# Will this change to a Trainium2 kernel pass its check?

The kernel runs 3 model parts in a row (fastc, vitl, phimoe) on the 8 cores of one Trainium2 chip. It is written with Tile and Bass and kept as a source tree under src/, which a build step joins into one file. The check builds it, runs it in the instruction-level simulator with the race detector on, and compares the outputs with a reference. The source before the change passes.

## The change

~~~diff
--- a/src/fastc/config.py
+++ b/src/fastc/config.py
@@ -12,6 +12,9 @@
 SCALE = 0.125
 W_F1UP = Weight("w_f1up", "fastc_w_f1up", D, HID, "cols", 4)
 W_F1DOWN = Weight("w_f1down", "fastc_w_f1down", HID, D, "rows", 4)
+W_Q = Weight("w_q", "fastc_w_q", D, D)
+W_K = Weight("w_k", "fastc_w_k", D, D)
+W_V = Weight("w_v", "fastc_w_v", D, D)
 W_O = Weight("w_o", "fastc_w_o", D, D)
 W_PW1 = Weight("w_pw1", "fastc_w_pw1", D, 2 * D)
 W_PW2 = Weight("w_pw2", "fastc_w_pw2", D, D)
@@ -19,15 +22,6 @@
 W_F2DOWN = Weight("w_f2down", "fastc_w_f2down", HID, D, "rows", 4)
 FFN1 = dict(tag="f1", gain="g_f1", bias="b_f1", up=W_F1UP, b_up="b_f1up", down=W_F1DOWN, b_down="b_f1down", n=WIN)
 FFN2 = dict(tag="f2", gain="g_f2", bias="b_f2", up=W_F2UP, b_up="b_f2up", down=W_F2DOWN, n=OUT)
-EARLY = [("g_f1", 4), ("b_f1", 4), ("b_f1up", 16), ("b_f1down", 4), ("g_a", 4), ("b_a", 4), ("b_qk", 1)]
+EARLY = [("g_f1", 4), ("b_f1", 4), ("b_f1up", 16), ("b_f1down", 4), ("g_a", 4), ("b_a", 4), ("b_qk", 8)]
 LATE = [("b_o", 4), ("g_c", 4), ("b_c", 4), ("b_pw1", 8), ("taps", 36), ("g_dw", 4), ("b_dw", 4), ("b_pw2", 4), ("g_f2", 4), ("b_f2", 4), ("b_f2up", 16)]
-ALL8 = ("core_a", "core_b", "hbm")
-SHARDS = {
-    "fastc_w_q": (None, ALL8),
-    "fastc_w_k": (None, ALL8),
-    "fastc_w_v": (None, ALL8),
-    "fastc_b_q": (ALL8,),
-    "fastc_b_k": (ALL8,),
-    "fastc_b_v": (ALL8,),
-}
 
--- a/src/fastc/ffn.py
+++ b/src/fastc/ffn.py
@@ -25,7 +25,7 @@
     half, xh = k.tile("half_b"), k.tile("xh")
     for m in range(c.CH):
         nc.vector.tensor_scalar(half[:, m : m + 1], k.col(f["b_down"], m), 0.5, None, OP.mult)
-        nc.gpsimd.tensor_scalar(xh[:, m, :], x[:, m, :], half[:, m : m + 1], None, OP.add)
+        nc.vector.tensor_scalar(xh[:, m, :], x[:, m, :], half[:, m : m + 1], None, OP.add)
     ps = [banks.next() for _ in range(c.CH)]
     for j in range(c.HID // 128):
         for m in range(c.CH):
--- a/src/fastc/load.py
+++ b/src/fastc/load.py
@@ -20,7 +20,7 @@
     ])
 def vectors(k, group, names, engine):
     get = lambda n: [(0, 0, params.whole(k.src(f"fastc_{n}")))]
-    row = lambda n, col: (0, col, k.src(f"fastc_{n}").rearrange("(o p) -> o p", o=1))
+    row = lambda n, col: (0, col, k.src(f"fastc_{n}").rearrange("(h d) -> h d", d=c.HEAD))
     special = {"b_qk": [row("b_q", 0), row("b_k", c.HEAD)], "taps": [(0, 0, k.src("fastc_taps").rearrange("j (c p) -> (j c) p", p=128))]}
     params.load(k, group, names, {n: special[n] if n in special else get(n) for n, _ in names}, engine)
 def rows(k):
@@ -31,14 +31,11 @@
 def early_weights(k):
     c.W_F1UP.load(k, range(2, 4))
     c.W_F1DOWN.load(k)
-    w = k.tile("w_qkv")
-    parts = [(w[:, :, i * 64 : i * 64 + 64], k.src(f"fastc_w_{n}").rearrange("(c p) n -> p c n", p=128)) for i, n in enumerate("qkv")]
-    k.stream.load([w], parts)
-def middle_weights(k):
-    for weight in (c.W_O, c.W_PW1, c.W_PW2, c.W_F2UP):
+    for weight in (c.W_V, c.W_Q, c.W_K):
         weight.load(k)
-def last_weights(k):
-    c.W_F2DOWN.load(k)
+def late_weights(k):
+    for weight in (c.W_O, c.W_PW1, c.W_PW2, c.W_F2UP, c.W_F2DOWN):
+        weight.load(k)
 def turn_window(k, ring):
     nc, tok, x0 = k.nc, k.tile("x_tok"), k.tile("x0")
     n = c.HALF
--- a/src/fastc/plan.py
+++ b/src/fastc/plan.py
@@ -14,19 +14,22 @@
         Buf("h_f1", wide(c.WIN), BF16, "f1", "f1"),
         Buf("hid_f1", [P, c.HID // P, c.WIN], BF16, "f1", "f1"),
         Buf("h_own", wide(c.OWN), BF16, "qkv", "qkv"),
-        Buf("h_all", [P, 8, c.CH, c.OWN], BF16, "start", "qkv"),
-        Buf("h_a", [P, c.CH, c.FIRST_B], BF16, "qkv", "qkv"),
-        Buf("cos_n", [P, 2, 10, 32], BF16, "start", "qkv"),
-        Buf("cos_r", [P, 2, 10, 4, 32], BF16, "qkv", "qkv"),
-        Buf("cos_t", [P, 2, 8, c.OWN], BF16, "qkv", "qkv"),
-        Buf("swap", [P, P], BF16, "qkv", "qkv"),
+        Buf("cos_n", [P, 2, 2, 32], BF16, "start", "qkv"),
+        Buf("cos_r", [P, 2, 2, 4, 32], BF16, "f1", "qkv"),
+        Buf("cos_t", [P, 2, c.OWN], BF16, "f1", "qkv"),
+        Buf("swap", [P, P], BF16, "f1", "qkv"),
+        Buf("w_qk", [P, c.CH, 8, P], BF16, "f1", "qkv"),
         Buf("qk", [P, 8, c.OWN], BF16, "qkv", "qkv"),
         Buf("qk_c", [P, 3, c.OWN], BF16, "qkv", "qkv"),
         Buf("qk_s", [P, 3, c.OWN], BF16, "qkv", "qkv"),
+        Buf("qk_own", [P, 8, c.OWN], BF16, "qkv", "attn"),
+        Buf("v_own_b", [P, c.D], BF16, "qkv", "attn"),
+        Buf("v_own_a", [c.A, c.D], BF16, "qkv", "attn"),
+        Buf("v_got_a", [c.A, 8, c.HEAD], BF16, "f1", "attn"),
         Buf("q_aug", [P, c.TOKENS], BF16, "f1", "attn"),
         Buf("k_aug", [P, c.TOKENS], BF16, "f1", "attn"),
         Buf("v_ext", [P, 10, c.HEAD + 1], BF16, "f1", "attn"),
-        Buf("bv_row", [P, c.HEAD], BF16, "start", "qkv"),
+        Buf("bv_row", [P, c.D], BF16, "start", "qkv"),
         Buf("mix_nat", [P, 1408], BF16, "f1", "mix"),
         Buf("mix_win", [P, 8, c.WIN], BF16, "mix", "mix"),
         Buf("mix_got", [P, 9, c.WIN], BF16, "start", "mix"),
@@ -49,10 +52,9 @@
         Buf("y0_a", [c.A, c.D], BF16, "leave", "v_mix"),
         Buf("y0_all_b", [P, 8, c.D], BF16, "leave", "v_mix"),
         Buf("y0_all_a", [c.A, 8, c.D], BF16, "leave", "v_mix"),
-        Buf("w_qkv", [P, c.CH, 192], BF16, "start", "qkv"),
     ]
-    for w, last in ((c.W_F1UP, "f1"), (c.W_F1DOWN, "f1"), (c.W_O, "mix"), (c.W_PW1, "conv"), (c.W_PW2, "conv"), (c.W_F2UP, "f2"), (c.W_F2DOWN, "leave")):
-        out += weight_bufs(w, "attn" if w is c.W_F2DOWN else "start", last, BF16)
+    for w, last in ((c.W_F1UP, "f1"), (c.W_F1DOWN, "f1"), (c.W_Q, "qkv"), (c.W_K, "qkv"), (c.W_V, "qkv"), (c.W_O, "mix"), (c.W_PW1, "conv"), (c.W_PW2, "conv"), (c.W_F2UP, "f2"), (c.W_F2DOWN, "leave")):
+        out += weight_bufs(w, "start" if last in ("f1", "qkv") else "attn", last, BF16)
     out += params.plan("early", c.EARLY, "start", "f1", "qkv") + params.plan("late", c.LATE, "start", "qkv", "f2")
     for tag, n, first, last in (("f1", c.WIN, "f1", "f1"), ("a", c.WIN, "qkv", "qkv"), ("c", c.WIN, "conv", "conv"), ("dw", c.OUT, "conv", "conv"), ("f2", c.OUT, "f2", "f2")):
         out += norm.plan(tag, c.CH, n, first, last)
--- a/src/fastc/qkv.py
+++ b/src/fastc/qkv.py
@@ -1,9 +1,9 @@
 from src.common import norm
-from src.common.consts import swap_halves
-from src.common.project import held_rows, held_weights
+from src.common.project import held_rows
 from src.common.types import ACT, OP, P
 from src.fastc import config as c
-CHUNKS = ((0, 3), (3, 6), (6, 8))
+GROUPS = ((0, 3), (3, 6), (6, 8))
+PARTS = (("b", c.A, c.B), ("a", 0, c.A))
 def constants(k):
     nc, q_aug, k_aug = k.nc, k.tile("q_aug"), k.tile("k_aug")
     nc.gpsimd.memset(q_aug[c.HEAD :, :], 0.0)
@@ -11,46 +11,55 @@
     nc.gpsimd.memset(k_aug[c.HEAD : c.HEAD + 1, :], 1.0)
     nc.gpsimd.memset(k.tile("v_ext")[:, :, c.HEAD : c.HEAD + 1], 1.0)
     nc.gpsimd.memset(k.tile("mix_nat")[:], 0.0)
-def spread(k, x, bank):
-    nc, own, al = k.nc, k.tile("h_own"), k.tile("h_all")
+def weights(k):
+    for at, w in ((0, c.W_Q), (c.HEAD, c.W_K)):
+        src = k.tile(f"{w.name}0")[:].rearrange("p c (h d) -> p c h d", d=c.HEAD)
+        k.nc.gpsimd.tensor_copy(k.tile("w_qk")[:, :, :, at : at + c.HEAD], src)
+def landing(k):
+    return [k.tile(n) for n in ("q_aug", "k_aug", "v_ext", "v_got_a")]
+def normed(k, x, bank):
+    nc, own = k.nc, k.tile("h_own")
     cen, rstd = norm.feature_norm(k, "a", x, bank, k.tile("mean512"))
     for at, src, n in ((0, c.HALO, c.A), (c.A, c.WIN_A + c.HALO, c.B)):
         r = rstd[:, src : src + n].unsqueeze(1).to_broadcast([P, c.CH, n])
         nc.vector.tensor_tensor(own[:, :, at : at + n], cen[:, :, src : src + n], r, OP.mult)
     for i in range(c.CH):
         nc.vector.tensor_scalar(own[:, i, :], own[:, i, :], k.col("g_a", i), k.col("b_a", i), OP.mult, OP.add)
-    k.exchange.everywhere(al[:], own[:], "R p c t -> S p R c t")
-def project(k, ring):
-    nc, al, w = k.nc, k.tile("h_all"), k.tile("w_qkv")
-    qk, qc, qs, table, swap = (k.tile(n) for n in ("qk", "qk_c", "qk_s", "cos_t", "swap"))
-    q_aug, k_aug, v = k.tile("q_aug"), k.tile("k_aug"), k.tile("v_ext")
-    swap_halves(k, swap, 32)
-    for lo, hi in CHUNKS:
-        n = (hi - lo) * c.OWN
-        view = lambda ps: ps[:, 0:n].rearrange("p (r t) -> p r t", t=c.OWN)
+def values(k, ring):
+    nc, own = k.nc, k.tile("h_own")
+    for part, at, n in PARTS:
         ps = ring.next()
-        first = held_weights(k, view(ps), w, lambda j: al[:, lo:hi, j, :], 0, 128)
-        lo or k.stream.gate(first)
-        nc.scalar.activation(qk[:, lo:hi, :], view(ps), ACT.Identity, bias=k.col("b_qk"))
+        held_rows(k, ps[0:n, :], lambda j: own[:, j, at : at + n], lambda j: c.W_V.at(k, j, 0, c.D), c.CH)
+        nc.vector.tensor_tensor(k.tile(f"v_own_{part}")[:], ps[0:n, :], k.tile("bv_row")[0:n, :], OP.add)
+def keys_and_queries(k, ring):
+    nc, own, w, table = k.nc, k.tile("h_own"), k.tile("w_qk"), k.tile("cos_t")
+    qk, qc, qs, out = (k.tile(n) for n in ("qk", "qk_c", "qk_s", "qk_own"))
+    for lo, hi in GROUPS:
+        n = hi - lo
+        view = lambda ps: ps[:, 0 : n * c.OWN].rearrange("p (r t) -> p r t", t=c.OWN)
+        ps = ring.next()
+        for h in range(lo, hi):
+            held_rows(k, view(ps)[:, h - lo, :], lambda j: w[:, j, h, :], lambda j: own[:, j, :], c.CH)
+        for h in range(lo, hi):
+            nc.scalar.activation(qk[:, h, :], view(ps)[:, h - lo, :], ACT.Identity, bias=k.col("b_qk", h))
         turned = ring.next()
-        nc.tensor.matmul(view(turned), lhsT=swap[:], rhs=qk[:, lo:hi, :], start=True, stop=True)
-        cut = lambda t: t[:, 0 : hi - lo, :]
-        nc.vector.tensor_tensor(cut(qc), qk[:, lo:hi, :], table[:, 0, lo:hi, :], OP.mult)
-        nc.vector.tensor_tensor(cut(qs), view(turned), table[:, 1, lo:hi, :], OP.mult)
-        for at, out in ((0, q_aug), (c.HEAD, k_aug)):
-            a, b = (t[at : at + c.HEAD, 0 : hi - lo, :] for t in (qc, qs))
-            for start, n_tok, own in ((0, c.A, slice(0, c.A)), (c.FIRST_B, c.B, slice(c.A, c.OWN))):
-                dst = out[0 : c.HEAD, start + n_tok * lo : start + n_tok * hi].rearrange("p (r t) -> p r t", t=n_tok)
-                nc.vector.tensor_tensor(dst, a[:, :, own], b[:, :, own], OP.add)
-    h_a = k.tile("h_a")
-    for j in range(c.CH):
-        nc.vector.tensor_copy(h_a[:, j, :].rearrange("p (r t) -> p r t", t=c.A), al[:, :, j, 0 : c.A])
-    bias = k.tile("bv_row")[:].unsqueeze(1).to_broadcast([P, 5, c.HEAD])
-    for b0 in (0, 5):
-        ps = ring.next()
-        for b in range(b0, b0 + 5):
-            at = (b - b0) * c.HEAD
-            tokens = lambda j: h_a[:, j, b * 128 : b * 128 + 128] if b < 2 else al[:, b - 2, j, c.A :]
-            held_rows(k, ps[:, at : at + c.HEAD], tokens, lambda j: w[:, j, 128:], c.CH)
-        nc.vector.tensor_tensor(v[:, b0 : b0 + 5, 0 : c.HEAD], ps[:, 0 : 5 * c.HEAD].rearrange("p (b d) -> p b d", d=c.HEAD), bias, OP.add)
+        nc.tensor.matmul(view(turned), lhsT=k.tile("swap")[:], rhs=qk[:, lo:hi, :], start=True, stop=True)
+        wide = lambda i: table[:, i, :].unsqueeze(1).to_broadcast([P, n, c.OWN])
+        nc.vector.tensor_tensor(qc[:, 0:n, :], qk[:, lo:hi, :], wide(0), OP.mult)
+        nc.vector.tensor_tensor(qs[:, 0:n, :], view(turned), wide(1), OP.mult)
+        nc.vector.tensor_tensor(out[:, lo:hi, :], qc[:, 0:n, :], qs[:, 0:n, :], OP.add)
+def send(k):
+    qk, v = k.tile("qk_own"), k.tile("v_ext")
+    heads = lambda t: t[:].rearrange("p (s d) -> p s d", d=c.HEAD)
+    pairs = [(v[:, 2:10, 0 : c.HEAD], heads(k.tile("v_own_b"))), (k.tile("v_got_a")[:], heads(k.tile("v_own_a")))]
+    for name, at in (("q_aug", 0), ("k_aug", c.HEAD)):
+        for part, first, n in PARTS:
+            start = c.FIRST_B if part == "b" else 0
+            dst = k.tile(name)[0 : c.HEAD, start : start + 8 * n].rearrange("p (r t) -> p r t", t=n)
+            pairs.append((dst, qk[at : at + c.HEAD, :, first : first + n]))
+    k.exchange.turn_over(pairs, "R p S t -> S p R t")
+def place(k):
+    v, got = k.tile("v_ext"), k.tile("v_got_a")
+    src = got[:].rearrange("p (b r) d -> p b r d", r=4)
+    return [k.nc.gpsimd.tensor_copy(v[r * c.A : r * c.A + c.A, 0:2, 0 : c.HEAD], src[:, :, r, :]) for r in range(4)][0]
 
--- a/src/fastc/rope.py
+++ b/src/fastc/rope.py
@@ -1,24 +1,29 @@
+from concourse import bass
+from src.common.consts import swap_halves
 from src.common.types import BF16, OP
 from src.fastc import config as c
 def load(k):
     nat = k.tile("cos_n")
-    copies = [(nat[:, i, :, :], k.src(f"fastc_{n}").rearrange("(b p) d -> p b d", p=128)) for i, n in enumerate(("cos", "sin"))]
+    pid = k.nc.sync.partition_id()
+    copies = []
+    for i, name in enumerate(("cos", "sin")):
+        src = k.src(f"fastc_{name}")
+        copies.append((nat[0 : c.A, i, 0, :], src[bass.ds(pid * c.A, c.A), :]))
+        copies.append((nat[:, i, 1, :], src[bass.ds(pid * c.B + c.FIRST_B, c.B), :]))
     k.stream.load([nat], copies)
-def make(k, ring):
-    nc, nat, rep, table = k.nc, k.tile("cos_n"), k.tile("cos_r"), k.tile("cos_t")
-    for g in range(4):
-        nc.gpsimd.tensor_copy(rep[:, 0, :, g, :], nat[:, 0, :, :])
-        nc.gpsimd.tensor_scalar(rep[:, 1, :, g, :], nat[:, 1, :, :], 1.0 if g % 2 else -1.0, None, OP.mult)
+def copies(k):
+    nc, nat, rep = k.nc, k.tile("cos_n"), k.tile("cos_r")
+    swap_halves(k, k.tile("swap"), 32)
+    for n, b in ((c.A, 0), (c.B, 1)):
+        for g in range(4):
+            nc.gpsimd.tensor_copy(rep[0:n, 0, b, g, :], nat[0:n, 0, b, :])
+            nc.gpsimd.tensor_scalar(rep[0:n, 1, b, g, :], nat[0:n, 1, b, :], 1.0 if g % 2 else -1.0, None, OP.mult)
+def turn(k, ring):
+    nc, rep, table = k.nc, k.tile("cos_r"), k.tile("cos_t")
+    ps = ring.next(BF16)
     for i in range(2):
-        for b0 in range(0, 10, 5):
-            ps = ring.next(BF16)
-            for b in range(b0, b0 + 5):
-                at = (b - b0) * 128
-                nc.tensor.transpose(ps[:, at : at + 128], rep[:, i, b, :, :].rearrange("p g d -> p (g d)"), k.tile("eye")[:])
-            for b in range(b0, b0 + 5):
-                at = (b - b0) * 128
-                if b < 2:
-                    nc.vector.tensor_copy(table[:, i, 4 * b : 4 * b + 4, 0 : c.A], ps[:, at : at + 128].rearrange("p (r a) -> p r a", a=c.A))
-                else:
-                    nc.vector.tensor_copy(table[:, i, b - 2, c.A :], ps[:, at : at + 128])
+        for b, n, at in ((0, c.A, 0), (1, c.B, c.A)):
+            out = ps[:, i * c.OWN + at : i * c.OWN + at + n]
+            nc.tensor.transpose(out, rep[0:n, i, b, :, :].rearrange("p g d -> p (g d)"), k.tile("eye")[0:n, 0:n])
+    nc.vector.tensor_copy(table[:].rearrange("p i t -> p (i t)"), ps[:, 0 : 2 * c.OWN])
 
--- a/src/main.py
+++ b/src/main.py
@@ -1,9 +1,8 @@
-from src.fastc import config as f_config
 from src.phimoe import config as p_config
 from src.schedule import run
 from src.vitl import config as v_config
 def input_shard_spec():
-    return {**f_config.SHARDS, **v_config.SHARDS, **p_config.SHARDS}
+    return {**v_config.SHARDS, **p_config.SHARDS}
 def tile_stack_fastc_vitl_phimoe_kernel(tc, ins, outs):
     run(tc, ins, outs)
 
--- a/src/schedule.py
+++ b/src/schedule.py
@@ -49,23 +49,27 @@
     f_load.rows(k)
     f_load.vectors(k, "late", f_config.LATE, k.nc.sync)
     f_conv.edges(k)
-    f_load.middle_weights(k)
     consts.make(k)
     f_load.turn_window(k, low)
     ar.enter("f1")
-    k.exchange.open(k.tile("h_all"))
     f_qkv.constants(k)
+    k.exchange.open(*f_qkv.landing(k))
+    f_rope.copies(k)
     hid = f_ffn.hidden(k, k.tile("x0"), f_config.FFN1, high, low, 2, lambda: turn(k, "early", high))
+    f_qkv.weights(k)
+    f_rope.turn(k, low)
     f_ffn.down(k, k.tile("x0"), k.tile("x1"), f_config.FFN1, hid, high)
     ar.enter("qkv")
-    f_qkv.spread(k, k.tile("x1"), high)
+    f_qkv.normed(k, k.tile("x1"), high)
+    f_qkv.values(k, low)
+    f_qkv.keys_and_queries(k, low)
+    f_qkv.send(k)
     turn(k, "late", low)
-    f_rope.make(k, low)
+    warm(k, 10, 3)
+    ar.enter("attn")
+    k.stream.gate(f_qkv.place(k))
     f_conv.diagonals(k)
-    warm(k, 20, 3)
-    f_qkv.project(k, high)
-    ar.enter("attn")
-    f_load.last_weights(k)
+    f_load.late_weights(k)
     v_load.first(k)
     k.exchange.open(k.tile("mix_got"))
     f_attend.run(k)
~~~

## Review

The diff makes qkv.send call k.exchange.turn_over on slices of q_aug, k_aug, v_ext and v_got_a, and makes schedule.py open all four with one k.exchange.open. Which file defines turn_over, open, everywhere and gate, and which other places in src/ call them?

~~~text
$ grep -rnE 'turn_over|exchange\.|def (open|everywhere|gate|enter)|\.gate\(|partition_id' src
src/vitl/mix.py:7:    k.exchange.turn_over([(got[:], k.tile("v_mix")[:])], "R p (S t) -> S p R t")
src/vitl/mix.py:19:        half or k.stream.gate(first)
src/vitl/qkv.py:20:    k.exchange.everywhere(al[:], own[:], "R p c t -> S p R c t")
src/vitl/qkv.py:29:            half or i or k.stream.gate(first)
src/schedule.py:56:    k.exchange.open(k.tile("h_all"))
src/schedule.py:70:    k.exchange.open(k.tile("mix_got"))
src/schedule.py:86:    k.exchange.open(k.tile("vx_all"))
src/schedule.py:103:    k.exchange.open(k.tile("v_got"))
src/schedule.py:133:    k.exchange.open(k.tile("p_all"))
src/common/flags.py:4:    def enter(self, names):
src/common/arena.py:46:    def enter(self, stage):
src/common/stream.py:9:    def gate(self, inst):
src/common/exchange.py:6:    def open(self, *landing):
src/common/exchange.py:10:    def everywhere(self, out, src, pattern):
src/common/exchange.py:12:    def turn_over(self, pairs, pattern):
src/common/gather.py:3:    k.exchange.open(*[a for _, a in pairs])
src/common/gather.py:4:    k.exchange.send([(a[:], own) for own, a in pairs], repeat="R p f -> S p R f")
src/phimoe/leave.py:19:    k.exchange.everywhere(dst, k.tile("p_part")[:], "R b f -> S R b f")
src/phimoe/load.py:14:    pid = k.nc.sync.partition_id()
src/fastc/mix.py:12:    k.exchange.turn_over(pairs, "R p S t -> S p R t")
src/fastc/mix.py:18:        m or k.stream.gate(first)
src/fastc/conv.py:12:    pid = k.nc.sync.partition_id()
src/fastc/conv.py:19:def gated(k, x, bank, ring):
src/fastc/load.py:7:    pid = nc.sync.partition_id()
src/fastc/qkv.py:22:    k.exchange.everywhere(al[:], own[:], "R p c t -> S p R c t")
src/fastc/qkv.py:33:        lo or k.stream.gate(first)
~~~

The grep put open at src/common/exchange.py:6, everywhere at 10 and turn_over at 12, gate at src/common/stream.py:9, and enter at src/common/arena.py:46. From the changed call k.exchange.turn_over: what does each method emit, on which engine or queue, and what tells the senders that landing tiles are free and the readers that data arrived?

~~~text
$ cat -n src/common/exchange.py | sed -n '1,40p'
1	from contextlib import ExitStack
2	from src.common.types import GROUPS
3	class Exchange:
4	    def __init__(self, tc):
5	        self.tc, self.stack, self.cc, self.landing = tc, None, None, []
6	    def open(self, *landing):
7	        assert self.cc is None
8	        self.stack, self.landing = ExitStack(), [t[:] for t in landing]
9	        self.cc = self.stack.enter_context(self.tc.collective(replica_groups=GROUPS, shared_outs=self.landing, sems=1))
10	    def everywhere(self, out, src, pattern):
11	        return self.send([(out, src)], repeat=pattern)
12	    def turn_over(self, pairs, pattern):
13	        return self.send(pairs, rearrange=pattern)
14	    def send(self, pairs, **how):
15	        (recv,) = self.cc.sems
16	        inc = sum(self.cc.remote_dma_broadcast_einops(out, src, remote_sem=recv, **how) for out, src in pairs)
17	        self.cc.wait_inc(recv, inc, acquire=self.landing)
18	        self.stack.close()
19	        self.cc = None
~~~

src/common/exchange.py lines 6 to 19 open one collective with shared_outs set to whole landing tiles and one semaphore, then send sums the increments of each pair and calls wait_inc once with acquire on those landing tiles. From those names: where does the library define collective, remote_dma_broadcast_einops and wait_inc?

~~~text
$ grep -rnE 'def (collective|remote_dma_broadcast_einops|wait_inc|remote_dma_broadcast|__enter__|__exit__|partition_id)|shared_outs|remote_sem' lib/concourse
(library or docs, not printed)
~~~

The search placed remote_dma_broadcast_einops at lib/concourse/bass.py line 811 but listed no definition of collective or wait_inc within its visible lines. From the send call in src/common/exchange.py line 16: which limits on partitions, element sizes, destinations and increments does that function apply to the six pairs of the changed send?

~~~text
$ cat -n lib/concourse/bass.py | sed -n '808,887p'
(library or docs, not printed)
~~~

bass.py lines 811 to 846 forward to a Rust method with strict_dest and exact_deps defaults, so those lines did not show the limits. From the acquire argument at src/common/exchange.py line 17 and shared_outs at line 9: what do the docs say of which accesses a collective orders, partial landing tiles, and encodable patterns?

~~~text
$ grep -rnE 'shared_outs|remote_dma_broadcast|acquire=|exact_deps|strict_dest|landing|wait_inc' docs
(library or docs, not printed)
~~~

The new open lists all four landing tiles of the send. From the schedule hunk: what stands before open and between open and send, on which rings, and where do later stages read the same tiles?

~~~text
$ cat -n src/schedule.py | sed -n '18,92p'
18	from src.phimoe import attend as p_attend
19	from src.phimoe import leave as p_leave
20	from src.phimoe import load as p_load
21	from src.phimoe import plan as p_plan
22	from src.phimoe import prepare as p_prepare
23	from src.phimoe import qkv as p_qkv
24	from src.vitl import attend as v_attend
25	from src.vitl import fold as v_fold
26	from src.vitl import leave as v_leave
27	from src.vitl import load as v_load
28	from src.vitl import mix as v_mix
29	from src.vitl import mlp as v_mlp
30	from src.vitl import plan as v_plan
31	from src.vitl import qkv as v_qkv
32	STAGES = ["start", "f1", "qkv", "attn", "mix", "conv", "f2", "leave", "v_in", "v_attn", "v_mix", "v_up", "v_down", "v_leave", "p_in", "p_attn", "p_out"]
33	def run(tc, ins, outs):
34	    with ExitStack() as stack:
35	        bufs = consts.plan("start", "p_out") + f_plan.bufs() + v_plan.bufs() + p_plan.bufs()
36	        k = Ctx(tc, ins, outs, stack, bufs, STAGES)
37	        with tc.manual_schedule():
38	            fastc(k)
39	            vitl(k)
40	            phimoe(k)
41	def fastc(k):
42	    ar = k.arena
43	    low, high, one = Ring(ar, [0, 1, 2, 3]), Ring(ar, [4, 5, 6, 7]), Ring(ar, [7])
44	    f_load.first_weights(k)
45	    f_load.window(k)
46	    f_load.vectors(k, "early", f_config.EARLY, k.nc.scalar)
47	    f_load.early_weights(k)
48	    f_rope.load(k)
49	    f_load.rows(k)
50	    f_load.vectors(k, "late", f_config.LATE, k.nc.sync)
51	    f_conv.edges(k)
52	    f_load.middle_weights(k)
53	    consts.make(k)
54	    f_load.turn_window(k, low)
55	    ar.enter("f1")
56	    k.exchange.open(k.tile("h_all"))
57	    f_qkv.constants(k)
58	    hid = f_ffn.hidden(k, k.tile("x0"), f_config.FFN1, high, low, 2, lambda: turn(k, "early", high))
59	    f_ffn.down(k, k.tile("x0"), k.tile("x1"), f_config.FFN1, hid, high)
60	    ar.enter("qkv")
61	    f_qkv.spread(k, k.tile("x1"), high)
62	    turn(k, "late", low)
63	    f_rope.make(k, low)
64	    f_conv.diagonals(k)
65	    warm(k, 20, 3)
66	    f_qkv.project(k, high)
67	    ar.enter("attn")
68	    f_load.last_weights(k)
69	    v_load.first(k)
70	    k.exchange.open(k.tile("mix_got"))
71	    f_attend.run(k)
72	    ar.enter("mix")
73	    f_mix.send(k)
74	    turn(k, "vitl", low)
75	    v_fold.run(k, high)
76	    warm(k, 8, 3)
77	    f_mix.project(k, k.tile("x1"), k.tile("x2"), low)
78	    ar.enter("conv")
79	    f_conv.gated(k, k.tile("x2"), high, low)
80	    v_load.second(k)
81	    f_conv.taps(k, low)
82	    f_conv.project(k, k.tile("x2"), k.tile("x3"), high, low)
83	    ar.enter("f2")
84	    hid = f_ffn.hidden(k, k.tile("x3"), f_config.FFN2, high, low, 3)
85	    ar.enter("leave")
86	    k.exchange.open(k.tile("vx_all"))
87	    v_qkv.constants(k)
88	    f_leave.finish(k, k.tile("x3"), hid, high)
89	    warm(k, 14, 3)
90	def vitl(k):
91	    ar = k.arena
92	    low, high, wide = Ring(ar, [0, 1, 2, 3]), Ring(ar, [4, 5, 6, 7]), Ring(ar, [6, 7])
~~~

The grep placed arena.enter at src/common/arena.py line 46, and the plan hunk moves the first stages of several Buf entries. How does the arena pick offsets, does it compare live ranges with a size limit, and what orders a new tile after the former users of its bytes?

~~~text
$ cat -n src/common/arena.py | sed -n '1,75p'
1	from typing import NamedTuple
2	from src.common.types import F32, P, PSUM, width_of
3	SBUF_BYTES = 206 * 1024
4	BANK_BYTES = 2048
5	BANKS = 8
6	class Buf(NamedTuple):
7	    name: str
8	    shape: list
9	    dtype: object
10	    first: str
11	    last: str
12	    @property
13	    def nbytes(self):
14	        cells = 1
15	        for n in self.shape[1:]:
16	            cells *= n
17	        return -(-cells * width_of(self.dtype) // 32) * 32
18	def weight_bufs(w, first, last, dtype):
19	    each = lambda s, i: s if isinstance(s, str) else s[i]
20	    return [Buf(f"{w.name}{i}", w.shape(), dtype, each(first, i), each(last, i)) for i in range(w.pieces)]
21	def layout(bufs, stages):
22	    at = {s: i for i, s in enumerate(stages)}
23	    placed, where = [], {}
24	    order = sorted(bufs, key=lambda b: -b.nbytes * (1 + at[b.last] - at[b.first]))
25	    for b in order:
26	        lo, hi = at[b.first], at[b.last]
27	        assert lo <= hi, b
28	        busy = sorted((o, o + n) for o, n, f, l in placed if f <= hi and lo <= l)
29	        off = 0
30	        for start, end in busy:
31	            if off + b.nbytes <= start:
32	                break
33	            off = max(off, end)
34	        assert off + b.nbytes <= SBUF_BYTES, f"no room for {b.name}: {off} + {b.nbytes}"
35	        assert b.name not in where, b.name
36	        placed.append((off, b.nbytes, lo, hi))
37	        where[b.name] = off
38	    return where
39	class Arena:
40	    def __init__(self, tc, stack, bufs, stages):
41	        self.bufs = {b.name: b for b in bufs}
42	        self.where = layout(bufs, stages)
43	        self.sbuf = stack.enter_context(tc.tile_pool(name="arena", bufs=1))
44	        self.psum = stack.enter_context(tc.tile_pool(name="banks", bufs=1, space=PSUM))
45	        self.live, self.order, self.now = {}, list(stages), 0
46	    def enter(self, stage):
47	        assert self.order.index(stage) >= self.now, stage
48	        self.now = self.order.index(stage)
49	    def tile(self, name):
50	        b = self.bufs[name]
51	        span = self.order.index(b.first), self.order.index(b.last)
52	        assert span[0] <= self.now <= span[1], f"{name} used in stage {self.order[self.now]}, planned {b.first} to {b.last}"
53	        if name not in self.live:
54	            self.live[name] = self.sbuf.tile(b.shape, b.dtype, name=name, tag=name, offset=self.where[name])
55	        return self.live[name]
56	    def banks(self, first, count=1, dtype=F32):
57	        cols = count * BANK_BYTES // width_of(dtype)
58	        tag = f"bank{first}x{count}{dtype}"
59	        return self.psum.tile([P, cols], dtype, name=tag.replace(".", "_"), tag=tag, offset=first * BANK_BYTES)
60	class Ring:
61	    def __init__(self, arena, firsts, width=1):
62	        self.arena, self.firsts, self.width, self.turn = arena, list(firsts), width, 0
63	    def next(self, dtype=F32):
64	        first = self.firsts[self.turn % len(self.firsts)]
65	        self.turn += 1
66	        return self.arena.banks(first, self.width, dtype)
~~~

Arena.layout at src/common/arena.py lines 21 to 38 first-fits by bytes times stages against 206 KiB; tile() asserts each stage span, and schedule.py lines 55 to 60 show open, constants, hidden and down. Open hazards: memory, landing writes, DMA queue order, PSUM banks, descriptor limits. From the plan hunk: which sizes and spans does the rest of the plan hold?

~~~text
$ cat -n src/fastc/plan.py | sed -n '1,70p'
1	from src.common import attention, norm, params
2	from src.common.arena import Buf, weight_bufs
3	from src.common.types import BF16, F32, P
4	from src.fastc import config as c
5	def bufs():
6	    wide = lambda n: [P, c.CH, n]
7	    out = [
8	        Buf("x_tok", [c.HALF, 2, c.D], BF16, "start", "start"),
9	        Buf("x0", wide(c.WIN), BF16, "start", "f1"),
10	        Buf("xh", wide(c.WIN), F32, "f1", "f1"),
11	        Buf("x1", wide(c.WIN), F32, "f1", "mix"),
12	        Buf("x2", wide(c.WIN), F32, "mix", "conv"),
13	        Buf("x3", wide(c.OUT), F32, "conv", "leave"),
14	        Buf("h_f1", wide(c.WIN), BF16, "f1", "f1"),
15	        Buf("hid_f1", [P, c.HID // P, c.WIN], BF16, "f1", "f1"),
16	        Buf("h_own", wide(c.OWN), BF16, "qkv", "qkv"),
17	        Buf("h_all", [P, 8, c.CH, c.OWN], BF16, "start", "qkv"),
18	        Buf("h_a", [P, c.CH, c.FIRST_B], BF16, "qkv", "qkv"),
19	        Buf("cos_n", [P, 2, 10, 32], BF16, "start", "qkv"),
20	        Buf("cos_r", [P, 2, 10, 4, 32], BF16, "qkv", "qkv"),
21	        Buf("cos_t", [P, 2, 8, c.OWN], BF16, "qkv", "qkv"),
22	        Buf("swap", [P, P], BF16, "qkv", "qkv"),
23	        Buf("qk", [P, 8, c.OWN], BF16, "qkv", "qkv"),
24	        Buf("qk_c", [P, 3, c.OWN], BF16, "qkv", "qkv"),
25	        Buf("qk_s", [P, 3, c.OWN], BF16, "qkv", "qkv"),
26	        Buf("q_aug", [P, c.TOKENS], BF16, "f1", "attn"),
27	        Buf("k_aug", [P, c.TOKENS], BF16, "f1", "attn"),
28	        Buf("v_ext", [P, 10, c.HEAD + 1], BF16, "f1", "attn"),
29	        Buf("bv_row", [P, c.HEAD], BF16, "start", "qkv"),
30	        Buf("mix_nat", [P, 1408], BF16, "f1", "mix"),
31	        Buf("mix_win", [P, 8, c.WIN], BF16, "mix", "mix"),
32	        Buf("mix_got", [P, 9, c.WIN], BF16, "start", "mix"),
33	        Buf("h_c", wide(c.WIN), BF16, "conv", "conv"),
34	        Buf("gate", [P, c.WIN], F32, "conv", "conv"),
35	        Buf("glu", wide(c.WIN), BF16, "conv", "conv"),
36	        Buf("edge", [P, 2], F32, "start", "conv"),
37	        Buf("tap_diag", [P, c.TAPS * c.CH, P], BF16, "qkv", "conv"),
38	        Buf("conv", wide(c.OUT), F32, "conv", "conv"),
39	        Buf("act", wide(c.OUT), BF16, "conv", "conv"),
40	        Buf("h_f2", wide(c.OUT), BF16, "f2", "f2"),
41	        Buf("hid_f2", [P, c.HID // P, c.OUT], BF16, "f2", "leave"),
42	        Buf("half_b", [P, c.CH], F32, "f1", "conv"),
43	        Buf("b_row", [P, c.D], BF16, "start", "leave"),
44	        Buf("g_out", [P, c.D], BF16, "start", "leave"),
45	        Buf("b_out", [P, c.D], BF16, "start", "leave"),
46	        Buf("res_b", [P, c.D], F32, "leave", "leave"),
47	        Buf("res_a", [c.A, c.D], F32, "leave", "leave"),
48	        Buf("y0_b", [P, c.D], BF16, "leave", "v_mix"),
49	        Buf("y0_a", [c.A, c.D], BF16, "leave", "v_mix"),
50	        Buf("y0_all_b", [P, 8, c.D], BF16, "leave", "v_mix"),
51	        Buf("y0_all_a", [c.A, 8, c.D], BF16, "leave", "v_mix"),
52	        Buf("w_qkv", [P, c.CH, 192], BF16, "start", "qkv"),
53	    ]
54	    for w, last in ((c.W_F1UP, "f1"), (c.W_F1DOWN, "f1"), (c.W_O, "mix"), (c.W_PW1, "conv"), (c.W_PW2, "conv"), (c.W_F2UP, "f2"), (c.W_F2DOWN, "leave")):
55	        out += weight_bufs(w, "attn" if w is c.W_F2DOWN else "start", last, BF16)
56	    out += params.plan("early", c.EARLY, "start", "f1", "qkv") + params.plan("late", c.LATE, "start", "qkv", "f2")
57	    for tag, n, first, last in (("f1", c.WIN, "f1", "f1"), ("a", c.WIN, "qkv", "qkv"), ("c", c.WIN, "conv", "conv"), ("dw", c.OUT, "conv", "conv"), ("f2", c.OUT, "f2", "f2")):
58	        out += norm.plan(tag, c.CH, n, first, last)
59	    out += attention.plan("fa", c.TOKENS // 256, c.TOKENS, "attn", "attn")
60	    for tag in ("rb", "ra"):
61	        out += norm.row_plan(tag, "leave", "leave")
62	    return out
~~~

The schedule hunk makes place's result, its first copy, the gate for the stream that carries late_weights, and the grep put gate at src/common/stream.py line 9. Which engines issue the stream's DMAs, what does gate make them wait for, and can the partition_id register of rope.load, taken on sync, serve all issuers?

~~~text
$ cat -n src/common/stream.py | sed -n '1,60p'
1	from concourse import mybir
2	from src.common.types import P
3	LANES = 12
4	SYNC = mybir.DependencyInfo(mybir.DependencyClass.Sync, mybir.DependencyReason.DATA)
5	class Stream:
6	    def __init__(self, tc):
7	        self.tc, self.nc, self.turn, self.after = tc, tc.nc, 0, None
8	        self.lanes = [tc.alloc_semaphore(f"stream{i}") for i in range(LANES)]
9	    def gate(self, inst):
10	        self.after = inst
11	    def load(self, tiles, copies, engine=None):
12	        engine = engine or self.nc.sync
13	        lane = self.lanes[self.turn % LANES]
14	        self.turn += 1
15	        done = {}
16	        with self.tc.tile_critical(name=f"load_{tiles[0].tensor.name if hasattr(tiles[0], 'tensor') else self.turn}", done=done) as section:
17	            for dst, src in copies:
18	                engine.dma_start(dst, src).then_inc(lane, 16)
19	            done[(lane, 16 * len(copies))] = [t[:] for t in tiles]
20	        if self.after is not None:
21	            self.tc.add_manual_dep(section, self.after.ins.name, SYNC, reason="stream gate")
22	class Weight:
23	    def __init__(self, name, source, rows, cols, axis="cols", pieces=1, part=P):
24	        self.name, self.source, self.axis, self.pieces, self.part = name, source, axis, pieces, part
25	        self.chunks, self.cols = rows // part, cols
26	        self.step = (cols if axis == "cols" else self.chunks) // pieces
27	    def shape(self):
28	        return [self.part, self.chunks, self.step] if self.axis == "cols" else [self.part, self.step, self.cols]
29	    def load(self, k, which=None):
30	        src = k.src(self.source).rearrange("(c p) n -> p c n", p=self.part)
31	        for i in range(self.pieces) if which is None else which:
32	            at = slice(i * self.step, (i + 1) * self.step)
33	            tile = k.tile(f"{self.name}{i}")
34	            k.stream.load([tile], [(tile[:], src[:, :, at] if self.axis == "cols" else src[:, at, :])])
35	    def at(self, k, chunk, lo, hi):
36	        if self.axis == "cols":
37	            i = lo // self.step
38	            return k.tile(f"{self.name}{i}")[:, chunk, lo - i * self.step : hi - i * self.step]
39	        i = chunk // self.step
40	        return k.tile(f"{self.name}{i}")[:, chunk - i * self.step, lo:hi]
~~~

Stream.load defaults to sync, so rope.load's four DMAs issue where its register lives; after a gate, each load adds a SYNC dependency on the gating instruction. Stream.load also cycles 12 lane semaphores and declares 16 counts per copy in done, so shifted lanes are a counting hazard. From the hit at 02-tile.md line 120: what guards a lane reused by another section?

~~~text
$ cat -n docs/trainium-docs/programming-models/02-tile.md | sed -n '112,150p'
(library or docs, not printed)
~~~

Docs lines 137 to 149 say done counts start at the section's entry, so sections may share a semaphore, and that ordering is then shared between Tile and kernel; they did not yet say how two in-flight lane users are kept apart. Same page, following lines: what remains the kernel's duty for shared lanes and for tiles replaced by later loads?

~~~text
$ cat -n docs/trainium-docs/programming-models/02-tile.md | sed -n '149,176p'
(library or docs, not printed)
~~~

Docs line 157 bears on the lane question: for a semaphore listed in done=, a section's increments are held back till the section before it has added its count; line 174 excepts increments from other cores. Line 153 covers waits on tensors. From names in the diff: how do held_rows and the bv_row load treat their arguments, and which src/ lines still use ALL8, h_all, w_qkv or the removed loaders?

~~~text
$ grep -rnE 'held_rows|bv_row|b_v\b|b_row|ALL8|h_all|middle_weights|last_weights|w_qkv|ap\.shape|src\.shape|def whole|def swap_halves|q_aug|v_ext' src
src/vitl/mix.py:2:from src.common.project import held_rows
src/vitl/mix.py:18:        first = held_rows(k, ps[:], lambda j: got[:, j, :], lambda j: c.W_O.at(k, j, at.start, at.stop), 8)
src/vitl/config.py:7:ALL8 = ("core_a", "core_b", "hbm")
src/vitl/config.py:8:SHARDS = {f"vitl_w_{n}": (None, ALL8) for n in "qkv"} | {f"vitl_b_{n}": (ALL8,) for n in "qkv"}
src/vitl/plan.py:9:        Buf("vw_qkv", [P, c.IN, 384], BF16, "mix", "v_in"),
src/vitl/plan.py:13:        Buf("vb_row", [P, P], BF16, "attn", "mix"),
src/vitl/plan.py:14:        Buf("vb_v", [P, P], F32, "mix", "v_in"),
src/vitl/plan.py:18:        Buf("v_ext2", [P, 8, 2, c.HEAD + 1], BF16, "leave", "v_attn"),
src/vitl/fold.py:4:    nc, raw, out, half = k.nc, k.tile("vw_raw"), k.tile("vw_qkv"), k.tile("vw_half")
src/vitl/fold.py:20:    nc.vector.tensor_tensor(k.tile("vb_v")[:], ps[:, 0:128], k.tile("vb_row")[:], OP.add)
src/vitl/attend.py:4:    v, mix = k.tile("v_ext2"), k.tile("v_mix")
src/vitl/load.py:8:    for tile, name in (("vb_row", "b_v"), ("vo_row", "b_o"), ("vd_row", "b_down")):
src/vitl/qkv.py:2:from src.common.project import held_rows, held_weights
src/vitl/qkv.py:7:    nc.gpsimd.memset(k.tile("v_ext2")[:, :, :, c.HEAD : c.HEAD + 1], 1.0)
src/vitl/qkv.py:22:    nc, al, w, v = k.nc, k.tile("vx_all"), k.tile("vw_qkv"), k.tile("v_ext2")
src/vitl/qkv.py:32:    row = k.tile("vb_v")[:].unsqueeze(1).to_broadcast([P, 4, P])
src/vitl/qkv.py:36:            held_rows(k, ps[:, r * 128 : r * 128 + 128], lambda j: al[:, half * 4 + r, j, :], lambda j: w[:, j, 256:], c.IN)
src/schedule.py:52:    f_load.middle_weights(k)
src/schedule.py:56:    k.exchange.open(k.tile("h_all"))
src/schedule.py:68:    f_load.last_weights(k)
src/common/params.py:16:            n, w = src.shape
src/common/params.py:27:def whole(ap):
src/common/project.py:6:def held_rows(k, out, x, w, chunks):
src/common/consts.py:21:def swap_halves(k, out, half):
src/fastc/config.py:24:ALL8 = ("core_a", "core_b", "hbm")
src/fastc/config.py:26:    "fastc_w_q": (None, ALL8),
src/fastc/config.py:27:    "fastc_w_k": (None, ALL8),
src/fastc/config.py:28:    "fastc_w_v": (None, ALL8),
src/fastc/config.py:29:    "fastc_b_q": (ALL8,),
src/fastc/config.py:30:    "fastc_b_k": (ALL8,),
src/fastc/config.py:31:    "fastc_b_v": (ALL8,),
src/fastc/plan.py:17:        Buf("h_all", [P, 8, c.CH, c.OWN], BF16, "start", "qkv"),
src/fastc/plan.py:26:        Buf("q_aug", [P, c.TOKENS], BF16, "f1", "attn"),
src/fastc/plan.py:28:        Buf("v_ext", [P, 10, c.HEAD + 1], BF16, "f1", "attn"),
src/fastc/plan.py:29:        Buf("bv_row", [P, c.HEAD], BF16, "start", "qkv"),
src/fastc/plan.py:43:        Buf("b_row", [P, c.D], BF16, "start", "leave"),
src/fastc/plan.py:52:        Buf("w_qkv", [P, c.CH, 192], BF16, "start", "qkv"),
src/fastc/leave.py:2:from src.common.project import held_rows
src/fastc/leave.py:13:        nc.vector.scalar_tensor_tensor(res[:], k.tile("b_row")[0:n, :], 0.5, turned[0:n, :], OP.mult, OP.add)
src/fastc/leave.py:15:        held_rows(k, ps[0:n, :], lambda j: hid[:, j, at : at + n], lambda j: c.W_F2DOWN.at(k, j, 0, c.D), 16)
(55 lines in all)
~~~

The grep gave 40 of 55 lines: held_rows sits at project.py line 6 and is used with partial rows in leave.py line 15; within those lines, h_all and the removed loaders have no user outside the replaced hunks. The load of bv_row was not shown. Memory, remote descriptor limits and the bias load stay open. Does the changed kernel pass the check?

## Verdict

1. The change projects all eight heads for a core's own tokens, then turns them over with six sends, instead of spreading normed tokens.
2. Landing: exchange.py line 9 puts the opened tiles in shared_outs; line 17 calls wait_inc once with the sum of all sends, acquiring those tiles. The new open lists q_aug, k_aug, v_ext and v_got_a, the four send destinations, after the constants' memsets. place is traced after that call. Likely closed.
3. Layout: v_ext blocks 2 to 9 take ranks 0 to 7; place puts rank 4b+r at rows r*A of block b, matching token order. The query and key slices use the former offsets.
4. Lanes: stream.py line 13 reuses 12 semaphores; each load lists its lane in done=, and by docs line 157 its increments are held back till the section before it on that lane has added its count, so the count mix is likely closed.
5. Queue: through gate, the later loads depend on place's first copy. place needs the sends, which are traced before the gated loads, so no cycle is seen.
6. Spans: the arena.py line 52 assertions hold for the new tiles in the diff.
7. Open: the full SBUF sum, remote descriptor limits for narrow slices, PSUM row tiles in rope.turn, and the load of the wider bv_row and b_qk. The weightiest is memory; moving four weights from start to attn likely relieves early stages, while attn gains small tiles. A pass is likeliest.

Forecast: passes.

## The check

~~~text
tile_stack_fastc_vitl_phimoe.py: 43 modules, 1464 lines
Relative error of output 0 in the simulator: 3.958e-03
Relative error of output 1 in the simulator: 4.674e-03
Relative error of output 2 in the simulator: 5.963e-03
1 passed
~~~

## What the pass rests on

The run printed 1 passed with errors near 4e-03 to 6e-03, so the change passes, though memory and descriptor limits were not traced. The likeliest support is the landing list that qkv.landing returns and schedule.py hands to exchange.open, used as shared_outs and acquire. In lib/concourse/tile.py, where are acquire and shared_outs described, and is an unlisted destination refused?

~~~text
$ grep -rnE 'shared_outs|acquire' lib/concourse/tile.py
(library or docs, not printed)
~~~

The grep pointed to tile.py line 980, which asserts that a send's destination is a declared shared_outs tensor, so a destination left out of the list handed to open is refused at trace time; acquire at lines 739 to 755 is separate. From that: which later accesses wait because of acquire, and what else waits?

~~~text
$ cat -n lib/concourse/tile.py | sed -n '726,804p'
(library or docs, not printed)
~~~

The lines showed that later accesses by this core to the buffers in acquire= are held until the arrivals, among other waits, and that for a slot in sems, without block_collective, the marker itself executes nothing. place also writes v_ext, so cutting v_got_a alone may not lose the wait; the try takes both out of acquire. From the hit at line 980: does the send itself order local accesses of its destination?

~~~text
$ cat -n lib/concourse/tile.py | sed -n '940,1018p'
(library or docs, not printed)
~~~

The lines showed that a send checks its destination's tensor against shared_outs and returns the increment to pass to wait_inc. The chosen guard is therefore acquire for v_ext and v_got_a: both leave it, since place reads one and writes the other, while q_aug and k_aug stay. Does the check then report unordered accesses, or does another wait still cover them?

In src/common/exchange.py line 17, acquire=self.landing makes later local accesses of landing tiles wait for the counted arrivals. place in src/fastc/qkv.py is traced after send, with turn, warm and ar.enter between them; it reads v_got_a and writes v_ext. Cutting those two tiles from acquire, while shared_outs and the counted total remain, should let Pool copy v_got_a with nothing ordering it behind the other cores' writes. The value sends come first of the six pairs, so the bytes have likely landed by then; the missing order should then show as a data race.

~~~diff
--- a/src/fastc/qkv.py
+++ b/src/fastc/qkv.py
@@ -57,6 +57,7 @@
             start = c.FIRST_B if part == "b" else 0
             dst = k.tile(name)[0 : c.HEAD, start : start + 8 * n].rearrange("p (r t) -> p r t", t=n)
             pairs.append((dst, qk[at : at + c.HEAD, :, first : first + n]))
+    k.exchange.landing = k.exchange.landing[:2]
     k.exchange.turn_over(pairs, "R p S t -> S p R t")
 def place(k):
     v, got = k.tile("v_ext"), k.tile("v_got_a")
~~~

The build succeeds and the run fails with a RaceCondition from the race detector, naming remote writes into v_got_a against the tensor_copy of place on Pool; an uninitialized read there is the less likely outcome.

~~~text
tile_stack_fastc_vitl_phimoe.py: 43 modules, 1465 lines
E   concourse.bass_interp.WorkerFailure: Worker process crashed during simulation: 3 (exit code 1), 4 (exit code 1), 7 (exit code 1)
E   Worker 3 raised RuntimeError: Attempt to read data for sbuf tensor v_got_a_319 (id: 39) accessed memory that's uninitialized [len(self.mem_ids) = 199]
E   caused by RuntimeError: in instruction I-720: OpDebugInfo(OpDebugInfoData { op_name: None, tensorizer_id: None, filename: Some("tile_stack_fastc_vitl_phimoe.py"), lineno: Some(862), bass_funcname: Some("fastc_qkv__place"), kernel_name: Some("test_tile_stack_fastc_vitl_phimoe:timed_kernel"), 
E   (The other workers' errors are in this exception's `raised`, and on stderr.)
1 failed
~~~

## Why

In src/common/exchange.py, send passes the summed increments to one wait_inc with acquire=self.landing. With q_aug, k_aug, v_ext and v_got_a in that list the check passed. With v_ext and v_got_a cut from it in src/fastc/qkv.py, after the same four tiles had been opened as shared_outs, worker 3 raised an uninitialized read of v_got_a in place. The order of that read behind the arrivals thus rested on acquire. Both tiles left together, so their shares are not separated; memory fit and descriptor limits were not isolated either.

The forecast of a RaceCondition slipped in supposing that the value bytes had likely landed before the copy; worker 3's read found memory of v_got_a uninitialized.

In these runs, acquiring every landing tile of each exchange held, while leaving two landing tiles of one exchange out of acquire failed.

Read before the verdict: src/common/exchange.py:1-40, lib/concourse/bass.py:808-887, src/schedule.py:18-92, src/common/arena.py:1-75, src/fastc/plan.py:1-70, src/common/stream.py:1-60, docs/trainium-docs/programming-models/02-tile.md:112-150, docs/trainium-docs/programming-models/02-tile.md:149-176.
